# Will this change to a Trainium2 kernel pass its check?

The kernel runs 3 model parts in a row (fastc, vitl, phimoe) on the 8 cores of one Trainium2 chip. It is written with Tile and Bass and kept as a source tree under src/, which a build step joins into one file. The check builds it, runs it in the instruction-level simulator with the race detector on, and compares the outputs with a reference. The source before the change passes.

## The change

~~~diff
--- a/src/common/consts.py
+++ b/src/common/consts.py
@@ -13,7 +13,7 @@
     for base in (0, 64):
         nc.vector.memset(kit.first[base : base + 1, :], 1.0)
     kit.scratch = zone.tile("scratch", [1, 1], F32)
-    kit.groups = Groups(kit, "small")
+    kit.groups, kit.pool_groups = Groups(kit, "small"), Groups(kit, "pool", 4)
     kit.power = zone.tile("power", [P, 1], F32)
     nc.vector.memset(kit.power[:], -0.5)
 def signed_swap(kit, zone, half, name):
@@ -57,11 +57,8 @@
         moves = []
         for start, rows, vector, width, col in self.parts:
             moves.append((self.raw[start : start + rows, col : col + width], flat(vector).rearrange("(n w) -> n w", w=width)))
-        if engine is self.kit.nc.gpsimd:
-            for dst, src in moves:
-                engine.dma_start(out=dst, in_=src)
-        else:
-            self.kit.groups.load(engine, moves, [self.raw])
+        groups = self.kit.pool_groups if engine is self.kit.nc.gpsimd else self.kit.groups
+        groups.load(engine, moves, [self.raw])
         return self
     def turn(self):
         kit = self.kit
--- a/src/fastc/layer.py
+++ b/src/fastc/layer.py
@@ -24,7 +24,7 @@
     env.mask = halo_mask(kit, const)
     return env
 def prepare_columns(kit, env, const, temp):
-    env.more = columns(kit).load(const, temp, 2, kit.nc.scalar)
+    env.more = columns(kit).load(const, temp, 2, kit.nc.gpsimd)
 def prepare_qkv(kit, env, const, temp):
     nc, ins = kit.nc, kit.ins
     env.rotation = Rotation(kit, const, temp, 3)
@@ -45,10 +45,10 @@
 def run(kit, env, prepare_others, turn_others):
     arena = kit.arena
     def behind():
+        env.first.turn()
         prepare_columns(kit, env, arena.const, arena.right)
         prepare_qkv(kit, env, arena.const, arena.right)
-        interleave(kit, env, arena.right)
-    hooks = (env.first.turn, behind)
+    hooks = (behind, lambda: interleave(kit, env, arena.right))
     warm(kit, 25, 7, "start")
     load_table(kit, Act.Silu)
     env.cols = env.first
--- a/src/fastc/load.py
+++ b/src/fastc/load.py
@@ -22,7 +22,7 @@
                 moves.append((t[:], src[bass.ds(first, n), :]))
                 self.raw[name, part], self.four[name, part] = t, temp.tile(f"{name}4_{part}", [n, 4, 32], BF)
             setattr(self, name, zone.tile(name, [P, C.OWN], BF))
-        kit.groups.load(kit.nc.scalar, moves, list(self.raw.values()))
+        kit.pool_groups.load(kit.nc.gpsimd, moves, list(self.raw.values()))
     def turn(self):
         nc, ident = self.kit.nc, self.kit.ident
         for k, name in enumerate(("cos", "sin")):
--- a/src/vitl/layer.py
+++ b/src/vitl/layer.py
@@ -32,11 +32,11 @@
     start(kit, env, x, arena.left.restart())
     steps = beside(x)
     full = arena.ring.tile("y1_full", [P, 8, C.D], BF, at=8 * 1024)
-    mlp(kit, env, arena.left, arena.keep, steps, lambda y1, cols: publish_y1(kit, full, y1, cols))
-def publish_y1(kit, full, y1, cols):
-    nc = kit.nc
+    mlp(kit, env, arena.left, arena.keep, steps, lambda y1, half: publish_y1(kit, full, y1, half))
+def publish_y1(kit, full, y1, half):
+    nc, cols = kit.nc, slice(half * 512, (half + 1) * 512)
     rows = kit.outs[1][:, :].rearrange("(r p) c -> p r c", p=P)
     nc.sync.dma_start(out=rows[:, 0, cols], in_=y1[:, cols])
     store = lambda: nc.sync.dma_start(out=rows[:, 1:8, cols], in_=full[:, 1:8, cols])
-    collect(kit, [(lambda r: full[:, r, cols], full[:, :, cols], y1[:, cols])], then=store, engines=(POOL, SP), stream=f"y1{cols.start}")
+    collect(kit, [(lambda r: full[:, r, cols], full[:, :, cols], y1[:, cols])], then=store, engines=(POOL, SP), stream=f"y1{half}")
 
--- a/src/vitl/mlp.py
+++ b/src/vitl/mlp.py
@@ -2,10 +2,9 @@
 from src.common.base import BF, F32, P, Act, Alu
 from src.common.norm import normed
 from src.vitl import config as C
-NORM, PRE, OUT, QUARTERS = (2, 3), (4, 5, 6), (0, 1), (1, 4)
+NORM, PRE, OUT = (2, 3), (4, 5, 6), (0, 1)
 ALL = slice(0, P)
 LAG = 2
-EARLY = 8
 def start(kit, env, x, zone):
     nc, cols = kit.nc, env.cols
     env.h = normed(kit, zone, NORM, [lambda: x[:]], [[(ALL, ALL, ALL)]], P, C.KC, lambda c: cols("g_m", c), lambda c: cols("b_m", c), C.EPS, "vm", idle=((12, 7),))
@@ -14,19 +13,18 @@
     nc.gpsimd.tensor_scalar(out=env.bias[:], in0=twice[:, bass.ds(kit.pid * 4, 32)], scalar1=C.SLOPE, scalar2=None, op0=Alu.mult)
     env.xb = zone.tile("vm_xb", [P, C.D], F32)
     nc.vector.tensor_tensor(out=env.xb[:], in0=x[:], in1=env.b_down[:], op=Alu.add)
-def mlp(kit, env, zone, keep, beside, part_done):
+def mlp(kit, env, zone, keep, beside, half_done):
     nc, stream, arena = kit.nc, env.stream, kit.arena
     y1 = keep.tile("y1", [P, C.D], BF, at=12 * 1024)
     hid = zone.tile("vm_hid", [P, 32, P], BF)
     ys = [arena.bank(f"vm_y{s}", [P, 512], F32, OUT[s]) for s in range(2)]
-    def down(out, m, half, cols=slice(0, 512), first=0):
+    def down(m, half):
         w = stream.get(f"v{'lr'[half]}{m // 8 * 2}")[:].rearrange("p (k n) -> p k n", k=8)
-        nc.tensor.matmul(out, lhsT=hid[:, m, :], rhs=w[:, m % 8, cols], start=m == first, stop=m == (EARLY - 1 if half and not first else 31))
-    def add(out, y, to):
-        nc.vector.scalar_tensor_tensor(out=out, in0=y, scalar=1.0 / C.SLOPE, in1=env.xb[:, to], op0=Alu.mult, op1=Alu.add)
-    def finish(y, to):
-        add(y1[:, to], y, to)
-        part_done(y1, to)
+        nc.tensor.matmul(ys[half][:], lhsT=hid[:, m, :], rhs=w[:, m % 8, :], start=m == 0, stop=m == 31)
+    def finish(half):
+        part = slice(half * 512, (half + 1) * 512)
+        nc.vector.scalar_tensor_tensor(out=y1[:, part], in0=ys[half][:], scalar=1.0 / C.SLOPE, in1=env.xb[:, part], op0=Alu.mult, op1=Alu.add)
+        half_done(y1, half)
     with kit.tc.manual_schedule(engines={kit.PE}):
         for m in range(32 + LAG):
             if m < 32:
@@ -36,13 +34,11 @@
                     nc.tensor.matmul(pre[:], lhsT=up[:, c, (m % 4) * P : (m % 4 + 1) * P], rhs=env.h[:, c, :], start=c == 0, stop=c == C.KC - 1)
                 nc.scalar.activation(out=hid[:, m, :], in_=pre[:], func=Act.Silu, scale=C.SLOPE, bias=env.bias[:, m : m + 1])
             if m >= LAG:
-                down(ys[0][:], m - LAG, 0)
-                if m - LAG < EARLY:
-                    down(ys[1][:], m - LAG, 1)
+                down(m - LAG, 0)
+                if m - LAG < 8:
+                    down(m - LAG, 1)
             for step in beside.get(m, ()) if m < 32 else ():
                 step()
-            if m - LAG == EARLY - 1:
-                add(env.xb[:, 512:], ys[1][:], slice(512, 1024))
             if m % 4 == 3 and m >= 7:
                 stream.done(f"vu{(m - 4) // 4}")
             if m >= LAG and (m - LAG) % 8 == 7:
@@ -52,14 +48,12 @@
             stream.refill()
         stream.done("vu7")
         stream.refill()
-        finish(ys[0][:], slice(0, 512))
-        for i in range(2):
-            y = arena.bank(f"vm_q{i}", [P, 256], F32, QUARTERS[i])
-            for m in range(EARLY, 32):
-                down(y[:], m, 1, slice(256 * i, 256 * i + 256), EARLY)
-                for step in beside.get(25 + m, ()) if not i else ():
-                    step()
-            finish(y[:], slice(512 + 256 * i, 768 + 256 * i))
+        finish(0)
+        for m in range(8, 32):
+            down(m, 1)
+            for step in beside.get(25 + m, ()):
+                step()
+        finish(1)
         for step in beside[64]:
             step()
 
~~~

## Review

The diff adds kit.pool_groups, a second Groups built as "pool" with a third argument 4, and sends loads through it. This grep for the class and its users asks where Groups is defined and which lines over src load or reach either object.

~~~text
$ grep -rnE 'Groups|groups|pool_groups' src
src/common/rank0.py:2:from concourse.replica_groups import get_cc_xor_peer_info
src/common/rank0.py:11:    with tc.collective(replica_groups=GROUP, sems=len(sets), shared_outs=wholes, alternate_barrier_sems=True, stream=stream) as cc:
src/common/project.py:1:def down(kit, groups, lhs, rhs, chunks, bias=None, between=None):
src/common/project.py:3:    for i, group in enumerate(groups):
src/common/consts.py:4:from src.common.group import Groups
src/common/consts.py:16:    kit.groups = Groups(kit, "small")
src/common/consts.py:64:            self.kit.groups.load(engine, moves, [self.raw])
src/common/exchange.py:9:    with tc.collective(replica_groups=GROUP, sems=len(sets), shared_outs=[move[0] for moves in sets for move in moves]) as cc:
src/common/group.py:1:class Groups:
src/fastc/attn.py:43:    groups = [[(y0[:], C.ALL)], [(y1[:], slice(P, C.WIN))]]
src/fastc/attn.py:44:    down(kit, groups, lambda c, part: window[:, c, part], lambda c: wo[:, c, :], 8, env.rows["o"][:])
src/fastc/ffn.py:34:    groups = [[(ys[t][rows, :], part) for rows, part in parts[t]] for t in range(2)]
src/fastc/ffn.py:35:    down(kit, groups, lambda c, part: hid[:, c, part], lambda c: wd[c // 8][:, c % 8, :], 16, env.rows[name][:])
src/fastc/load.py:25:        kit.groups.load(kit.nc.scalar, moves, list(self.raw.values()))
~~~

The class is at src/common/group.py line 1; the loads through it are consts.py line 64 and fastc/load.py line 25. This read follows that hit and asks how many semaphores a Groups holds and how it rotates them.

~~~text
$ cat -n src/common/group.py | sed -n '1,60p'
1	class Groups:
2	    def __init__(self, kit, name, n=2):
3	        self.kit, self.name, self.n, self.count = kit, name, n, 0
4	        self.sems = [kit.tc.alloc_semaphore(f"{name}{i}") for i in range(n)]
5	    def load(self, engine, moves, tiles):
6	        sem, done = self.sems[self.count % self.n], {}
7	        self.count += 1
8	        with self.kit.tc.tile_critical(name=f"{self.name}_{self.count}", done=done):
9	            for dst, src in moves:
10	                engine.dma_start(out=dst, in_=src).then_inc(sem, 16)
11	            done[(sem, 16 * len(moves))] = tiles
~~~

The grep placed the constructor at src/common/consts.py line 16 and the load at line 64. This read asks what surrounds them: what the columns class allocates, in which zones, and what turn() does with the raw tile.

~~~text
$ cat -n src/common/consts.py | sed -n '1,80p'
1	import math
2	from concourse.masks import make_identity
3	from src.common.base import BF, F32, P, Alu, flat, row
4	from src.common.group import Groups
5	def constants(kit):
6	    nc, zone = kit.nc, kit.arena.const
7	    kit.ident = zone.tile("ident", [P, P], BF)
8	    make_identity(nc, kit.ident[:])
9	    kit.ones = zone.tile("ones", [P, 512], BF)
10	    nc.vector.memset(kit.ones[:], 1.0)
11	    kit.first = zone.tile("first", [P, P], BF)
12	    nc.vector.memset(kit.first[:], 0.0)
13	    for base in (0, 64):
14	        nc.vector.memset(kit.first[base : base + 1, :], 1.0)
15	    kit.scratch = zone.tile("scratch", [1, 1], F32)
16	    kit.groups = Groups(kit, "small")
17	    kit.power = zone.tile("power", [P, 1], F32)
18	    nc.vector.memset(kit.power[:], -0.5)
19	def signed_swap(kit, zone, half, name):
20	    nc = kit.nc
21	    out = zone.tile(name, [P, P], BF)
22	    for base in range(0, P, 2 * half):
23	        lo, hi = slice(base, base + half), slice(base + half, base + 2 * half)
24	        nc.vector.tensor_scalar(out=out[:, lo], in0=kit.ident[:, hi], scalar1=-1.0, scalar2=None, op0=Alu.mult)
25	        nc.vector.tensor_copy(out[:, hi], kit.ident[:, lo])
26	    return out
27	def zero_rows(kit, zone, name, n):
28	    t = zone.tile(name, [P, n], BF)
29	    kit.nc.vector.memset(t[:], 0.0)
30	    return t
31	def load_bias(kit, zone, name, vector, engine):
32	    t = zero_rows(kit, zone, name, math.prod(vector.shape))
33	    engine.dma_start(out=t[0:1, :], in_=row(vector))
34	    return t
35	def load_row(kit, zone, name, vector, engine):
36	    t = zone.tile(name, [1, math.prod(vector.shape)], BF)
37	    engine.dma_start(out=t[:], in_=row(vector))
38	    return t
39	def load_column(kit, zone, name, vector, engine):
40	    t = zone.tile(name, [math.prod(vector.shape), 1], BF)
41	    engine.dma_start(out=t[:], in_=vector[:].unsqueeze(1))
42	    return t
43	class Columns:
44	    def __init__(self, kit, name):
45	        self.kit, self.name, self.parts, self.n, self.at = kit, name, [], 0, {}
46	    def add(self, key, vector, width=P, col=0, same_rows=False):
47	        rows = math.prod(vector.shape) // width
48	        start = self.parts[-1][0] if same_rows else self.n
49	        self.parts.append((start, rows, vector, width, col))
50	        if not same_rows:
51	            self.at[key] = self.n
52	            self.n += rows
53	        return self
54	    def load(self, zone, temp, bank, engine):
55	        self.raw = temp.tile(self.name + "_raw", [self.n, P], BF)
56	        self.tile, self.bank = zone.tile(self.name, [P, self.n], F32), bank
57	        moves = []
58	        for start, rows, vector, width, col in self.parts:
59	            moves.append((self.raw[start : start + rows, col : col + width], flat(vector).rearrange("(n w) -> n w", w=width)))
60	        if engine is self.kit.nc.gpsimd:
61	            for dst, src in moves:
62	                engine.dma_start(out=dst, in_=src)
63	        else:
64	            self.kit.groups.load(engine, moves, [self.raw])
65	        return self
66	    def turn(self):
67	        kit = self.kit
68	        turned = kit.arena.bank(self.name + "_turned", [P, self.n], F32, self.bank)
69	        kit.nc.tensor.matmul(turned[:], lhsT=self.raw[:], rhs=kit.ident[0 : self.n, 0 : self.n], start=True, stop=True)
70	        kit.nc.vector.tensor_copy(self.tile[:], turned[:])
71	        return self
72	    def __call__(self, key, k=0):
73	        j = self.at[key] + k
74	        return self.tile[:, j : j + 1]
~~~

Each Groups rotates n semaphores (group.py line 6) and hands a count of 16 per move to tile_critical as done (line 11); before the change, consts.py lines 60-62 bypass it on gpsimd. This grep follows Columns.load and Rotation, and asks how many loads over src reach each rotation and on which engine.

~~~text
$ grep -rnE '\.load\(|Rotation\(|Columns\(|columns\(|\.turn\b|prepare_columns|prepare_qkv|\.pool_queue|tile_critical|alloc_semaphore|prepare_others|turn_others' src
src/vitl/layer.py:14:    env.cols = columns(kit).load(const, temp, 7, nc.gpsimd)
src/vitl/weights.py:21:def columns(kit):
src/vitl/weights.py:22:    c = Columns(kit, "vcols")
src/schedule.py:28:        y0, rest, publish = fastc.run(kit, env, prepare, lambda: [other.cols.turn() for other in others])
src/common/flow.py:14:        self.sems = {name: kit.tc.alloc_semaphore(f"{prefix}_{name}") for name in names}
src/common/stream.py:12:        self.sems = [kit.tc.alloc_semaphore(f"stream{i}") for i in range(FLIGHTS)]
src/common/stream.py:26:        with kit.tc.tile_critical(name=f"load{self.next}", done=done):
src/common/consts.py:64:            self.kit.groups.load(engine, moves, [self.raw])
src/common/attend.py:26:    with tc.tile_critical(name=n, done=done):
src/common/attend.py:56:            f.turn.up(inst)
src/common/attend.py:115:                f.turn.wait(nc.scalar, turns)
src/common/group.py:4:        self.sems = [kit.tc.alloc_semaphore(f"{name}{i}") for i in range(n)]
src/common/group.py:8:        with self.kit.tc.tile_critical(name=f"{self.name}_{self.count}", done=done):
src/phimoe/layer.py:16:    env.cols = columns(kit).load(const, temp, 6, nc.gpsimd)
src/phimoe/layer.py:69:        26: [attn.turn],
src/phimoe/weights.py:19:def columns(kit):
src/phimoe/weights.py:20:    c = Columns(kit, "pcols")
src/fastc/layer.py:20:    env.first = first_columns(kit).load(const, temp, 0, kit.nc.scalar)
src/fastc/layer.py:26:def prepare_columns(kit, env, const, temp):
src/fastc/layer.py:27:    env.more = columns(kit).load(const, temp, 2, kit.nc.scalar)
src/fastc/layer.py:28:def prepare_qkv(kit, env, const, temp):
src/fastc/layer.py:30:    env.rotation = Rotation(kit, const, temp, 3)
src/fastc/layer.py:45:def run(kit, env, prepare_others, turn_others):
src/fastc/layer.py:48:        prepare_columns(kit, env, arena.const, arena.right)
src/fastc/layer.py:49:        prepare_qkv(kit, env, arena.const, arena.right)
src/fastc/layer.py:51:    hooks = (env.first.turn, behind)
src/fastc/layer.py:58:    qkv(kit, env, x, arena.left.restart(), lambda: (env.more.turn(), env.rotation.turn(), set_half_bias(kit, env)))
src/fastc/layer.py:63:    prepare_others()
src/fastc/layer.py:69:        turn_others()
src/fastc/weights.py:19:def _columns(kit, name, keys):
src/fastc/weights.py:20:    c = Columns(kit, name)
src/fastc/weights.py:24:def first_columns(kit):
src/fastc/weights.py:25:    return _columns(kit, "f1cols", ("g_f1", "b_f1", "b_f1up"))
src/fastc/weights.py:26:def columns(kit):
src/fastc/weights.py:27:    return _columns(kit, "fcols", ("g_a", "b_a", "g_c", "b_c", "b_pw1", "g_dw", "b_dw", "g_f2", "b_f2", "b_f2up", "taps"))
src/fastc/load.py:25:        kit.groups.load(kit.nc.scalar, moves, list(self.raw.values()))
~~~

The same group.py line 8 relies on tile_critical with done. This grep asks where the library defines it.

~~~text
$ grep -rnE 'tile_critical|done_sem|critical_done|done: ' lib/concourse
(library or docs, not printed)
~~~

The load grep shows four loads bound for kit.pool_groups: vitl/layer.py 14, phimoe/layer.py 16, fastc/layer.py 27 and the Rotation's load; only fastc/layer.py 20 stays on kit.groups, however many times each runs. The library grep pointed to tile_rust.pyi line 849; this read asks what tile_critical with done demands of engine, count and semaphore.

~~~text
$ cat -n lib/concourse/tile_rust.pyi | sed -n '820,899p'
(library or docs, not printed)
~~~

The tile_critical contract decides whether the pool loads stay ordered. fastc/layer.py lines 45-69, shown by the load grep, hold the moved turn and the hooks; this read asks what memory and banks these steps use and in which order they are traced.

~~~text
$ cat -n src/fastc/layer.py | sed -n '1,80p'
1	from src.common.base import BF, F32, P, Act, Alu, Env, row
2	from src.common.consts import load_bias, load_column, load_row, signed_swap, zero_rows
3	from src.common.late import Late, ready
4	from src.common.rank0 import collect
5	from src.common.warm import load_table, spread_row, warm
6	from src.fastc import config as C
7	from src.fastc.attn import attention, start_mixed
8	from src.fastc.conv import conv
9	from src.fastc.ffn import ffn
10	from src.fastc.final import final
11	from src.fastc.load import Rotation, diagonals, halo_mask, load_x
12	from src.fastc.qkv import interleave, qkv, start_qkv
13	from src.fastc.weights import columns, first_columns
14	PARTS = [[(C.ALL, C.ALL)], [(slice(0, C.N1), slice(P, C.WIN))]]
15	OWN_PARTS = [[(C.ALL, C.ALL)], [(C.TO_A, slice(120, C.OWN))]]
16	def begin(kit, stream, const, temp, keep):
17	    env = Env()
18	    env.stream = stream
19	    env.x = [ready(x) for x in load_x(kit, temp)]
20	    env.first = first_columns(kit).load(const, temp, 0, kit.nc.scalar)
21	    env.rows = {"f1": load_bias(kit, kit.arena.rows, "row_f1", kit.ins["fastc_b_f1down"], kit.nc.scalar)}
22	    start_qkv(kit, env, keep)
23	    env.swap = signed_swap(kit, const, 32, "swap32")
24	    env.mask = halo_mask(kit, const)
25	    return env
26	def prepare_columns(kit, env, const, temp):
27	    env.more = columns(kit).load(const, temp, 2, kit.nc.scalar)
28	def prepare_qkv(kit, env, const, temp):
29	    nc, ins = kit.nc, kit.ins
30	    env.rotation = Rotation(kit, const, temp, 3)
31	    env.row_qk = zero_rows(kit, kit.arena.rows, "row_qk", 2 * C.D)
32	    both = env.row_qk[0:1, :].rearrange("p (h t e) -> p h t e", t=2, e=C.E)
33	    for t, name in enumerate("qk"):
34	        nc.gpsimd.dma_start(out=both[:, :, t, :], in_=row(ins["fastc_b_" + name]).rearrange("p (h e) -> p h e", e=C.E))
35	def prepare(kit, env, const, temp):
36	    nc, ins = kit.nc, kit.ins
37	    for key, name in (("f2", "b_f2down"), ("o", "b_o"), ("pw2", "b_pw2"), ("pw1", "b_pw1")):
38	        env.rows[key] = load_bias(kit, kit.arena.rows, "row_" + key, ins["fastc_" + name], nc.gpsimd)
39	    env.rows["g_out"], env.rows["b_out"] = (load_row(kit, temp, "row_" + n, ins["fastc_" + n], nc.gpsimd) for n in ("g_out", "b_out"))
40	    env.bv = load_column(kit, const, "fbv", ins["fastc_b_v"], nc.gpsimd)
41	def set_half_bias(kit, env):
42	    env.half_bias = kit.arena.const.tile("half_bias", [P, C.KC], F32)
43	    at = env.cols.at["b_pw1"] + C.KC
44	    kit.nc.vector.tensor_scalar(out=env.half_bias[:], in0=env.cols.tile[:, at : at + C.KC], scalar1=0.5, scalar2=None, op0=Alu.mult)
45	def run(kit, env, prepare_others, turn_others):
46	    arena = kit.arena
47	    def behind():
48	        prepare_columns(kit, env, arena.const, arena.right)
49	        prepare_qkv(kit, env, arena.const, arena.right)
50	        interleave(kit, env, arena.right)
51	    hooks = (env.first.turn, behind)
52	    warm(kit, 25, 7, "start")
53	    load_table(kit, Act.Silu)
54	    env.cols = env.first
55	    x = ffn(kit, env, "f1", env.x, C.WINDOW, C.WIN, PARTS, arena.left, arena.keep, hooks)
56	    env.stream.done("qk")
57	    env.cols = env.more
58	    qkv(kit, env, x, arena.left.restart(), lambda: (env.more.turn(), env.rotation.turn(), set_half_bias(kit, env)))
59	    env.stream.refill(upto=18)
60	    prepare(kit, env, arena.const, arena.keep)
61	    env.diag = diagonals(kit, arena.right.restart(), env.cols)
62	    start_mixed(kit, env, arena.right)
63	    prepare_others()
64	    def meanwhile():
65	        load_table(kit, Act.Silu)
66	        for n, bank in (("g_out", 2), ("b_out", 3)):
67	            setattr(env, n, arena.rows.tile("f" + n, [P, C.D], BF))
68	            spread_row(kit, getattr(env, n)[:], env.rows[n], bank, n)
69	        turn_others()
70	    x = attention(kit, env, x, arena.left.restart(), arena.right, meanwhile)
71	    x = conv(kit, env, x, arena.left.restart(), arena.keep.restart())
72	    x = ffn(kit, env, "f2", x, C.OWNED, C.OWN, OWN_PARTS, arena.right.restart(), arena.keep)
73	    env.stream.refill()
74	    y0 = final(kit, env, 0, x[0](), arena.left.restart(), arena.keep)
75	    rest = Late(C.TO_A.stop, lambda: final(kit, env, 1, x[1](), arena.keep, arena.keep))
76	    return y0, rest, lambda: publish(kit, y0, rest())
77	def publish(kit, b, a):
78	    nc = kit.nc
79	    full = nc.dram_tensor("y0_full", [C.T, C.D], BF)
80	    out = kit.outs[0]
~~~

For tile_critical the stub shows a signature and no rule on reused counts. In fastc/layer.py the new behind() would turn first, then load columns and rotation, before interleave. The load grep also showed phimoe/layer.py line 69 placing steps at numbered positions, as mlp's beside does; which steps stand at which positions while mlp now keeps ys[1] in bank 1 throughout?

~~~text
$ cat -n src/phimoe/layer.py | sed -n '1,80p'
1	from src.common.base import BF, F32, P, Alu, Env
2	from src.common.consts import load_row, signed_swap
3	from src.phimoe import config as C
4	from src.phimoe.attn import Attention
5	from src.phimoe.finish import Finish
6	from src.phimoe.last import Last
7	from src.phimoe.norm import Norm
8	from src.phimoe.qkv import Qkv
9	from src.phimoe.weights import columns
10	from src.vitl.config import SLOPE
11	from concourse import bass
12	def prepare(kit, stream, const, temp):
13	    nc, ident = kit.nc, kit.ident
14	    env = Env()
15	    env.stream = stream
16	    env.cols = columns(kit).load(const, temp, 6, nc.gpsimd)
17	    env.swap = signed_swap(kit, const, 64, "swap64")
18	    own = temp.tile("p_own32", [64, C.MINE], F32)
19	    nc.vector.reduce_sum(out=own[:], in_=ident[0:64, 0:64].rearrange("p (b g) -> p b g", g=C.G), axis=kit.X)
20	    env.own = const.tile("p_own", [64, C.MINE], BF)
21	    nc.vector.tensor_copy(env.own[:], own[:])
22	    env.mean, env.ones32 = const.tile("p_mean", [P, P], BF), const.tile("p_ones32", [C.B, P], F32)
23	    nc.gpsimd.memset(env.mean[:], 1.0 / 1024)
24	    nc.gpsimd.memset(env.ones32[:], 1.0)
25	    env.ident32 = const.tile("p_ident32", [C.B, C.B], F32)
26	    nc.gpsimd.tensor_copy(env.ident32[:], ident[0 : C.B, 0 : C.B])
27	    flags, flag = temp.tile("p_flags", [P, 8], F32), const.tile("p_flag", [P, 1], F32)
28	    nc.gpsimd.memset(flags[:], 0.0)
29	    nc.gpsimd.memset(flags[:, 7:8], 1.0)
30	    nc.gpsimd.tensor_copy(flag[:], flags[:, bass.ds(kit.pid, 1)])
31	    env.only7, env.flag_row = const.tile("p_only7", [P, C.B], BF), const.tile("p_flag_row", [1, C.B], BF)
32	    nc.gpsimd.tensor_scalar(out=env.only7[:], in0=ident[:, P - C.B :], scalar1=flag[:], scalar2=None, op0=Alu.mult)
33	    nc.gpsimd.tensor_scalar(out=env.flag_row[:], in0=kit.ones[0:1, 0 : C.B], scalar1=flag[0:1, :], scalar2=None, op0=Alu.mult)
34	    row = load_row(kit, temp, "p_row_down", kit.ins["vitl_b_down"], nc.gpsimd)
35	    env.row17 = const.tile("p_row17", [1, 1024], BF)
36	    nc.gpsimd.tensor_scalar(out=env.row17[:], in0=row[:], scalar1=SLOPE, scalar2=None, op0=Alu.mult)
37	    return env
38	def turn_keys(kit, env):
39	    nc = kit.nc
40	    env.keys = kit.arena.rows.restart().tile("p_keys", [P, C.MINE, C.S + 1], BF)
41	    past = env.stream.get("kpast")[:].rearrange("p (n e) -> p n e", e=P)
42	    for i in range(C.MINE // 2):
43	        out = kit.arena.bank(f"kt{i}", [P, 2, C.S], F32, (2, 3, 4, 5, 0, 1)[i % 6])
44	        for k in range(2):
45	            for s in range(2):
46	                nc.tensor.matmul(out[:, k, s * P : (s + 1) * P], lhsT=past[:, 4 * i + 2 * k + s, :], rhs=kit.ident[:], start=True, stop=True)
47	        nc.vector.tensor_copy(env.keys[:, 2 * i : 2 * i + 2, 0 : C.S], out[:])
48	    env.stream.done("kpast")
49	def beside_mlp(kit, env, vit, x):
50	    arena = kit.arena
51	    low, big, small = arena.right.part(0, 10 * 1024), arena.right.part(14 * 1024, 8 * 1024), arena.keep.part(0, 8 * 1024)
52	    late = arena.right.part(10 * 1024, 4 * 1024)
53	    keys, env.y1 = env.keys, low.tile("l_y1", [P, 8, C.B], BF)
54	    last, norm, qkv = Last(kit, env, vit, big, small), Norm(kit, env, small), Qkv(kit, env, small)
55	    attn, end = Attention(kit, env, late, small), Finish(kit, env, big, small)
56	    return {
57	        0: [lambda: last.send(vit.h, x)],
58	        2: [attn.clear, end.clear],
59	        8: [last.up],
60	        10: [last.down],
61	        15: [last.total],
62	        16: [norm.center],
63	        17: [norm.scale],
64	        19: [norm.apply],
65	        20: [lambda: qkv.project(norm.h, range(0, 3))],
66	        21: [lambda: qkv.project(norm.h, range(3, 5)), lambda: qkv.value(norm.h)],
67	        22: [lambda: qkv.rotate(keys, attn.diagonal())],
68	        23: [lambda: attn.scores(keys)],
69	        26: [attn.turn],
70	        27: [lambda: attn.mix(qkv.v)],
71	        29: [lambda: end.product(attn.mixed, range(0, 8))],
72	        30: [lambda: end.product(attn.mixed, range(8, 16)), end.send],
73	        64: [end.total],
74	    }
~~~

The hooks tuple goes to ffn (fastc/layer.py line 55) and mlp banks come from arena.bank. This grep over src asks which lines use hooks and how bank places a tile.

~~~text
$ grep -rnE 'hooks|\bbank\(|bank=|def bank|bank, |between|OUT\b|PRE\b|NORM\b|BANKS?\b' src
src/vitl/mlp.py:5:NORM, PRE, OUT, QUARTERS = (2, 3), (4, 5, 6), (0, 1), (1, 4)
src/vitl/mlp.py:11:    env.h = normed(kit, zone, NORM, [lambda: x[:]], [[(ALL, ALL, ALL)]], P, C.KC, lambda c: cols("g_m", c), lambda c: cols("b_m", c), C.EPS, "vm", idle=((12, 7),))
src/vitl/mlp.py:21:    ys = [arena.bank(f"vm_y{s}", [P, 512], F32, OUT[s]) for s in range(2)]
src/vitl/mlp.py:34:                pre = arena.bank(f"vm_pre{m}", [P, P], F32, PRE[m % 3])
src/vitl/mlp.py:57:            y = arena.bank(f"vm_q{i}", [P, 256], F32, QUARTERS[i])
src/vitl/attn.py:7:OUT = (0, 1)
src/vitl/attn.py:31:        y = kit.arena.bank(f"vo_y{s}", [P, 512], F32, OUT[s])
src/vitl/qkv.py:6:NORM, QK, V = 0, (1, 2, 3, 4), (5, 6)
src/vitl/qkv.py:13:    turned = kit.arena.bank("v_zt", [P, C.HALF, P], F32, NORM)
src/vitl/qkv.py:20:def qkv(kit, env, y0, zone, keep, between):
src/vitl/qkv.py:30:            out = arena.bank(f"{n}ps{m}", [P, P], F32, QK[i % 4])
src/vitl/qkv.py:40:    between()
src/vitl/qkv.py:44:        out = arena.bank(f"vps{s}", [P, 512], F32, V[s])
src/common/norm.py:4:BANK = 512
src/common/norm.py:28:def normed(kit, zone, banks, tiles, picks, width, chunks, gain, bias, eps, name, func=Act.Identity, idle=(), hooks=(), works=(), last=None):
src/common/norm.py:31:    turned = [kit.arena.bank(f"{name}_t{i}", [128, half, width], F32, b) for i, b in enumerate(banks)]
src/common/norm.py:32:    assert half * width <= BANK
src/common/norm.py:44:        if t < len(hooks):
src/common/norm.py:45:            hooks[t]()
src/common/warm.py:2:def warm(kit, n, bank, name):
src/common/warm.py:3:    scratch = kit.arena.bank("warm_" + name, [P, 512], F32, bank)
src/common/warm.py:8:def spread_row(kit, out, row, bank, name):
src/common/warm.py:10:    ps = kit.arena.bank("spread_" + name, [P, n], F32, bank)
src/common/arena.py:5:BANK = 2 * KB
src/common/arena.py:34:    def bank(self, name, shape, dtype, bank):
src/common/arena.py:35:        return self.psum.tile(list(shape), dtype, name=name, offset=bank * BANK)
src/common/arena.py:36:    def banks(self, name, shape, dtype, numbers):
src/common/arena.py:37:        return [self.bank(f"{name}{i}", shape, dtype, n) for i, n in enumerate(numbers)]
src/common/project.py:1:def down(kit, groups, lhs, rhs, chunks, bias=None, between=None):
src/common/project.py:4:        if i == 1 and between:
src/common/project.py:5:            between()
src/common/consts.py:54:    def load(self, zone, temp, bank, engine):
src/common/consts.py:68:        turned = kit.arena.bank(self.name + "_turned", [P, self.n], F32, self.bank)
src/common/attend.py:15:    out, turned = arena.bank(n + "_out", [P, 512], F32, 6), arena.bank(n + "_turn", [P, 512], F32, 7)
src/common/attend.py:16:    back = turned if heads == 2 else arena.bank(n + "_back", [P, 512], F32, 2)
src/common/attend.py:31:                nc.tensor.matmul(bank, lhsT=kit.ones[:, 0:P], rhs=kit.ones[:, 0 : bank.shape[1]], start=True, stop=True)
src/phimoe/norm.py:11:        mean = kit.arena.bank("n_mean", [P, C.B], F32, MEAN)
src/phimoe/norm.py:20:        var = kit.arena.bank("n_var", [C.B, 1], F32, VAR)
src/phimoe/norm.py:31:        spread = kit.arena.bank("n_spread", [P, C.B], F32, SPREAD)
src/phimoe/layer.py:43:        out = kit.arena.bank(f"kt{i}", [P, 2, C.S], F32, (2, 3, 4, 5, 0, 1)[i % 6])
(80 lines in all)
~~~

The layer lines place phimoe steps at 0 to 30 of mlp's loop and end.total at 64, but bank numbers are constants held elsewhere (MEAN, VAR, SPREAD in phimoe/norm.py); hooks[t]() fires per tile at norm.py 44-45. Which bank number does each phimoe step use, bank 1 above all?

~~~text
$ grep -rnE '^[A-Z][A-Z0-9_, ]* = |\.banks?\(|^    def |ACC|BANK' src/phimoe
src/phimoe/norm.py:4:MEAN, VAR, SPREAD = 3, 7, 2
src/phimoe/norm.py:5:KC = 8
src/phimoe/norm.py:7:    def __init__(self, kit, env, zone):
src/phimoe/norm.py:9:    def center(self):
src/phimoe/norm.py:11:        mean = kit.arena.bank("n_mean", [P, C.B], F32, MEAN)
src/phimoe/norm.py:18:    def scale(self):
src/phimoe/norm.py:20:        var = kit.arena.bank("n_var", [C.B, 1], F32, VAR)
src/phimoe/norm.py:28:    def apply(self):
src/phimoe/norm.py:31:        spread = kit.arena.bank("n_spread", [P, C.B], F32, SPREAD)
src/phimoe/config.py:1:B, D, E, S, G = 32, 2048, 128, 256, 4
src/phimoe/config.py:2:KC = D // 128
src/phimoe/config.py:3:MINE = 16
src/phimoe/config.py:4:EPS = 1e-6
src/phimoe/config.py:5:SCALE = 0.088388348
src/phimoe/layer.py:43:        out = kit.arena.bank(f"kt{i}", [P, 2, C.S], F32, (2, 3, 4, 5, 0, 1)[i % 6])
src/phimoe/last.py:5:UP, DOWN, TOTAL = 2, 3, 2
src/phimoe/last.py:6:KC = 8
src/phimoe/last.py:8:    def __init__(self, kit, env, vit, big, small):
src/phimoe/last.py:10:    def send(self, h, x):
src/phimoe/last.py:18:    def up(self):
src/phimoe/last.py:21:        pre = kit.arena.bank("l_pre", [P, 4, C.B], F32, UP)
src/phimoe/last.py:28:    def down(self):
src/phimoe/last.py:31:        out = kit.arena.bank("l_down", [P, KC, C.B], F32, DOWN)
src/phimoe/last.py:44:    def total(self):
src/phimoe/last.py:46:        out = kit.arena.bank("l_total", [P, KC, C.B], F32, TOTAL)
src/phimoe/attn.py:4:ROWS = C.MINE * C.G
src/phimoe/attn.py:5:SCORES, TURN, NEW, MIX = 3, 7, 2, 3
src/phimoe/attn.py:7:    def __init__(self, kit, env, zone, more):
src/phimoe/attn.py:10:    def clear(self):
src/phimoe/attn.py:12:    def diagonal(self):
src/phimoe/attn.py:15:    def scores(self, keys):
src/phimoe/attn.py:17:        s = kit.arena.bank("p_s", [ROWS, C.S + 1], F32, SCORES)
src/phimoe/attn.py:31:    def turn(self):
src/phimoe/attn.py:33:        turned = kit.arena.bank("p_pt", [P, 2, ROWS], F32, TURN)
src/phimoe/attn.py:36:        spread = kit.arena.bank("p_newps", [C.MINE, ROWS], F32, NEW)
src/phimoe/attn.py:41:    def mix(self, v):
src/phimoe/attn.py:44:        out, new = kit.arena.bank("p_mixps", [P, ROWS], F32, MIX), kit.arena.bank("p_mixnew", [P, ROWS], F32, NEW)
src/phimoe/finish.py:4:OUT, SUM, Y = 2, 3, (2, 7, 4, 5)
src/phimoe/finish.py:5:N = C.MINE
src/phimoe/finish.py:7:    def __init__(self, kit, env, big, zone):
(56 lines in all)
~~~

In the lines shown, phimoe constants name banks 2, 3, 4, 5 and 7; phimoe/qkv.py constants were not shown. norm.py lines 44-45 fire hooks[t] for each tile, and the change moves the column and rotation loads from hook 1 to hook 0, behind the turn; interleave stays in hook 1. What stands before, between and after those two hooks, and does something read the turned columns first?

~~~text
$ cat -n src/common/norm.py | sed -n '26,82p'
26	    else:
27	        engine.tensor_scalar(out=out, in0=in_, scalar1=gain, scalar2=bias, op0=Alu.mult, op1=Alu.add)
28	def normed(kit, zone, banks, tiles, picks, width, chunks, gain, bias, eps, name, func=Act.Identity, idle=(), hooks=(), works=(), last=None):
29	    nc = kit.nc
30	    half = chunks // 2
31	    turned = [kit.arena.bank(f"{name}_t{i}", [128, half, width], F32, b) for i, b in enumerate(banks)]
32	    assert half * width <= BANK
33	    h = zone.tile(name + "_h", [128, chunks, width], BF)
34	    def empty(t, cols):
35	        for k in range(half):
36	            for i in range(2):
37	                c = i * half + k
38	                engine = nc.vector if i and func is Act.Identity else nc.scalar
39	                affine(kit, last if t and last else engine, h[:, c, cols], turned[i][:, k, cols], gain(c), bias(c), func)
40	    for t, tile in enumerate(tiles):
41	        x = tile()
42	        z = zone.tile(f"{name}_z{t}", [x.shape[0], chunks * 128], BF)
43	        normalize(kit, zone, x, z[:], eps, f"{name}{t}", nc.scalar if t and not last else None)
44	        if t < len(hooks):
45	            hooks[t]()
46	        if t < len(idle):
47	            warm(kit, *idle[t], f"{name}{t}")
48	        for c in range(chunks):
49	            for part, tokens, cols in picks[t]:
50	                nc.tensor.matmul(turned[c // half][:, c % half, cols], lhsT=z[part, c * 128 : (c + 1) * 128], rhs=kit.ident[part, tokens], start=True, stop=True)
51	        empty(t, picks[t][0][2])
52	        if t < len(works):
53	            works[t](h)
54	    return h
~~~

The stub line 849 left open what a done critical on the GpSimd queue waits for, which decides whether vitl, phimoe, rotation and more loads are ordered. This grep of docs asks what rules stand there for tile_critical, done, and a GpSimd DMA that increments a semaphore.

~~~text
$ grep -rnE 'tile_critical|done=|[Gg]p[Ss]imd DMA|DMA.*then_inc' docs
(library or docs, not printed)
~~~

norm.py answered the hook question: hook 0 runs before the first transposes and empty(), so the turn stays ahead of readers. The docs (02-tile.md, Critical sections) say done= counts start at section entry. Item 8 there wants the semaphore of a GpSimd DMA free of other increments, not listed within For_i, If, Switch or block, and with a total over all sections of no more than 65,535. Open: banks of phimoe/qkv.py, the schedule's surroundings, collect's streams. Does the changed kernel pass its check?

## Verdict

1. The change moves four loads to pool_groups on GpSimd, issues two of them from hook 0, and keeps ys[1] as one bank 1 accumulator instead of an early part and two quarters.
2. Before, Tile ordered vcols and pcols, and small ordered the others. Now group.py 6-11 gives done= counts. The load sites are vitl/layer.py 14, phimoe/layer.py 16, fastc/layer.py 27 and load.py 25: four loads on four semaphores if each runs once. schedule.py was not read, so a surrounding loop or branch is open, likely absent.
3. norm.py 43-51: hook 0 precedes the transposes and empty(), so env.first is turned before gain is used. The allocation order in arena.right stays columns, rotation, interleave, which closes the question of offsets.
4. more and rotation are turned later, in qkv (fastc/layer.py 58), after their loads.
5. Bank 1 now stays live through the beside steps from 2 to 56. Printed phimoe constants are 2, 3 and 7 in last, norm and attn, and 2, 3, 7, 4, 5 in finish; PRE is 4, 5, 6. phimoe/qkv.py's banks were not shown: open, and the risk that weighs most. A step there in bank 1 would wait on ys[1] and deadlock; likely it uses 2, 3 or 7.
6. The sum xb + y/SLOPE covers chunks 0-31 once, with start at 0 and stop at 31. Publishing uses two collectives; rank0.py was not read beyond its grep line, so that is open but likely sound.

Forecast: passes.

## The check

~~~text
tile_stack_fastc_vitl_phimoe.py: 38 modules, 1519 lines
Relative error of output 0 in the simulator: 3.740e-03
Relative error of output 1 in the simulator: 4.559e-03
Relative error of output 2 in the simulator: 5.979e-03
1 passed
~~~

## What the pass rests on

The check passed with errors near 4e-03 to 6e-03. The verdict left phimoe/qkv.py's banks open; this grep turns to env.first.turn(), which the change puts inside behind(). Which lines of src/fastc pass hooks to normed, name its gain and bias, and read env.cols or env.first?

~~~text
$ grep -rnE 'hooks|normed\(|env\.first|env\.cols|cols\(|def behind' src/fastc
src/fastc/layer.py:20:    env.first = first_columns(kit).load(const, temp, 0, kit.nc.scalar)
src/fastc/layer.py:43:    at = env.cols.at["b_pw1"] + C.KC
src/fastc/layer.py:44:    kit.nc.vector.tensor_scalar(out=env.half_bias[:], in0=env.cols.tile[:, at : at + C.KC], scalar1=0.5, scalar2=None, op0=Alu.mult)
src/fastc/layer.py:47:    def behind():
src/fastc/layer.py:48:        env.first.turn()
src/fastc/layer.py:51:    hooks = (behind, lambda: interleave(kit, env, arena.right))
src/fastc/layer.py:54:    env.cols = env.first
src/fastc/layer.py:55:    x = ffn(kit, env, "f1", env.x, C.WINDOW, C.WIN, PARTS, arena.left, arena.keep, hooks)
src/fastc/layer.py:57:    env.cols = env.more
src/fastc/layer.py:61:    env.diag = diagonals(kit, arena.right.restart(), env.cols)
src/fastc/conv.py:9:    nc, cols = kit.nc, env.cols
src/fastc/conv.py:42:    normed(kit, zone, NORM, [lambda t=t: t()[:] for t in tiles], C.WINDOW, C.WIN, C.KC, lambda c: cols("g_c", c), lambda c: cols("b_c", c), C.EPS, "gate", hooks=(lambda: None, first_u), works=(first, second), last=nc.scalar)
src/fastc/conv.py:48:    nc, cols, arena = kit.nc, env.cols, kit.arena
src/fastc/conv.py:57:    s = normed(kit, zone, NORM, taps, FROM_TAPS, 168, C.KC, lambda c: cols("g_dw", c), lambda c: cols("b_dw", c), C.EPS, "dw", func=Act.Silu, idle=((0, 7), (5, 7)))
src/fastc/ffn.py:7:def ffn(kit, env, name, tiles, picks, width, parts, zone, keep, hooks=()):
src/fastc/ffn.py:8:    nc, cols, stream, arena = kit.nc, env.cols, env.stream, kit.arena
src/fastc/ffn.py:10:    bias = lambda m: cols(f"b_{name}up", m)
src/fastc/ffn.py:29:    normed(kit, zone, NORM, [lambda t=t: t()[:] for t in tiles], picks, width, C.KC, lambda c: cols("g_" + name, c), lambda c: cols("b_" + name, c), C.EPS, name, hooks=hooks, works=(first, second), last=nc.vector)
src/fastc/load.py:48:        nc.vector.tensor_scalar(out=diag[:, k, :], in0=kit.ident[:], scalar1=cols("taps", k), scalar2=0.5, op0=Alu.mult, op1=Alu.mult)
src/fastc/qkv.py:52:    nc, cols = kit.nc, env.cols
src/fastc/qkv.py:63:    hooks, works = (behind, lambda: (turn(0), turn(1))), (first, second)
src/fastc/qkv.py:64:    normed(kit, zone, NORM, [lambda t=t: t()[:] for t in tiles], C.OWNED, C.OWN, C.KC, lambda c: cols("g_a", c), lambda c: cols("b_a", c), C.EPS, "qkv", hooks=hooks, works=works, last=nc.scalar)
~~~

The verdict's most weighty open point was the banks of phimoe/qkv.py beside mlp's bank 1 accumulator. This grep over that one file asks which bank numbers its project, value and rotate steps use.

~~~text
$ grep -rnE '^[A-Z]|bank|def ' src/phimoe/qkv.py
3:QK, V, OTHER = 3, 7, 2
4:N = C.MINE
6:    def __init__(self, kit, env, zone):
8:    def project(self, h, heads):
11:            self.both = kit.arena.bank("p_qk", [P, 5 * N], F32, QK)
18:    def value(self, h):
21:        out = kit.arena.bank("p_vps", [N, P], F32, V)
29:    def rotate(self, keys, spread):
31:        other = kit.arena.bank("p_other", [P, 5 * N], F32, OTHER)
~~~

The two greps answered both questions: ffn.py line 29 hands hooks to normed with gain and bias from cols, and phimoe/qkv.py line 3 names banks 3, 7 and 2, so bank 1 is not taken there. This try moves env.first.turn() from hook 0 to hook 1. Does norm.py line 51 then read unwritten columns?

The moved call env.first.turn() at fastc/layer.py line 48 must be traced no later than hook 0, since norm.py line 51 calls empty() for the first tile after that hook and the transposes, and takes gain and bias from the columns tile that turn() writes (consts.py line 67). Placed in hook 1, the turn is traced after the first tile's affine steps and ordered behind them as a later write, so those steps read SBUF that nothing has written, and the kernel should fail as a bad read.

~~~diff
--- a/src/fastc/layer.py
+++ b/src/fastc/layer.py
@@ -45,10 +45,9 @@
 def run(kit, env, prepare_others, turn_others):
     arena = kit.arena
     def behind():
-        env.first.turn()
         prepare_columns(kit, env, arena.const, arena.right)
         prepare_qkv(kit, env, arena.const, arena.right)
-    hooks = (behind, lambda: interleave(kit, env, arena.right))
+    hooks = (behind, lambda: (env.first.turn(), interleave(kit, env, arena.right)))
     warm(kit, 25, 7, "start")
     load_table(kit, Act.Silu)
     env.cols = env.first
~~~

Bad read: the check should report an uninitialized read of the f1cols tile by an activation or tensor_scalar of f1's normed, in the simulator and likely on every core, before outputs are compared.

~~~text
tile_stack_fastc_vitl_phimoe.py: 38 modules, 1518 lines
E   concourse.bass_interp.DeadlockException: Deadlock detected!
E   Tile w14_738 (needed by I-5025, InstRemoteWaitInc from src/common/stream.py:26) is waiting for a slot of tag 'offset=24576 bytes=8192 bufs=1 align_bytes=32' of pool 'sbuf' (bufs=1); all of that tag's slots are held by w0_162.
E   Tile w15_743 (needed by I-5030, InstRemoteWaitInc from src/common/stream.py:26) is waiting for a slot of tag 'offset=32768 bytes=8192 bufs=1 align_bytes=32' of pool 'sbuf' (bufs=1); all of that tag's slots are held by w1_167.
E   Tile w16_748 (needed by I-5035, InstRemoteWaitInc from src/common/stream.py:26) is waiting for a slot of tag 'offset=40960 bytes=8192 bufs=1 align_bytes=32' of pool 'sbuf' (bufs=1); all of that tag's slots are held by w2_172.
E   Tile w17_753 (needed by I-5040, InstRemoteWaitInc from src/common/stream.py:26) is waiting for a slot of tag 'offset=49152 bytes=8192 bufs=1 align_bytes=32' of pool 'sbuf' (bufs=1); all of that tag's slots are held by w3_177.
E   Tile w19_1846 (needed by I-5098, InstRemoteWaitInc from src/common/stream.py:26) is waiting for a slot of tag 'offset=65536 bytes=8192 bufs=1 align_bytes=32' of pool 'sbuf' (bufs=1); all of that tag's slots are held by w5_188.
E   Tile w20_1851 (needed by I-5103, InstRemoteWaitInc from src/common/stream.py:26) is waiting for a slot of tag 'offset=73728 bytes=8192 bufs=1 align_bytes=32' of pool 'sbuf' (bufs=1); all of that tag's slots are held by w6_194.
E   Tile w21_1856 (needed by I-5108, InstRemoteWaitInc from src/common/stream.py:26) is waiting for a slot of tag 'offset=81920 bytes=8192 bufs=1 align_bytes=32' of pool 'sbuf' (bufs=1); all of that tag's slots are held by w7_200.
E   Tile w22_2107 (needed by I-5113, InstRemoteWaitInc from src/common/stream.py:26) is waiting for a slot of tag 'offset=90112 bytes=8192 bufs=1 align_bytes=32' of pool 'sbuf' (bufs=1); all of that tag's slots are held by w8_205.
E   Tile w23_2112 (needed by I-5118, InstRemoteWaitInc from src/common/stream.py:26) is waiting for a slot of tag 'offset=98304 bytes=8192 bufs=1 align_bytes=32' of pool 'sbuf' (bufs=1); all of that tag's slots are held by w9_210.
E   Tile w24_2118 (needed by I-5123, InstRemoteWaitInc from src/common/stream.py:26) is waiting for a slot of tag 'offset=106496 bytes=8192 bufs=1 align_bytes=32' of pool 'sbuf' (bufs=1); all of that tag's slots are held by w10_717.
E   Tile w25_2124 (needed by I-5128, InstRemoteWaitInc from src/common/stream.py:26) is waiting for a slot of tag 'offset=114688 bytes=8192 bufs=1 align_bytes=32' of pool 'sbuf' (bufs=1); all of that tag's slots are held by w11_723.
E   Tile w26_2385 (needed by I-5134, InstRemoteWaitInc from src/common/stream.py:26) is waiting for a slot of tag 'offset=122880 bytes=8192 bufs=1 align_bytes=32' of pool 'sbuf' (bufs=1); all of that tag's slots are held by w12_728.
E   Tile w27_2391 (needed by I-5139, InstRemoteWaitInc from src/common/stream.py:26) is waiting for a slot of tag 'offset=131072 bytes=8192 bufs=1 align_bytes=32' of pool 'sbuf' (bufs=1); all of that tag's slots are held by w13_733.
E   Tile f1cols_turned_405 (needed by I-406, InstMatmult from src/common/consts.py:66) is waiting for a slot of tag 'offset=0 bytes=2048 bufs=1 align_bytes=32' of pool 'psum' (bufs=1); all of that tag's slots are held by f1_t0_243.
E   Tile w32_3492 (needed by I-5204, InstRemoteWaitInc from src/common/stream.py:26) is waiting for a slot of tag 'offset=57344 bytes=8192 bufs=1 align_bytes=32' of pool 'sbuf' (bufs=1); all of that tag's slots are held by w18_1538.
E   If the tiles on a line above must be live at the same time, raise bufs= for their tag or give some of them another tag.
E   If tiles on the same bytes must be live at the same time, give one of them other bytes, for example with offset= or a larger ring window.
Core 0 deadlocked waiting for tile slot w14_738 (space=SB, bytes=1048576, tag=Some("offset=24576 bytes=8192 bufs=1 align_bytes=32_sbuf_95")) in I-5025
Core 0 deadlocked waiting for tile slot w15_743 (space=SB, bytes=1048576, tag=Some("offset=32768 bytes=8192 bufs=1 align_bytes=32_sbuf_95")) in I-5030
Core 0 deadlocked waiting for tile slot w16_748 (space=SB, bytes=1048576, tag=Some("offset=40960 bytes=8192 bufs=1 align_bytes=32_sbuf_95")) in I-5035
Core 0 deadlocked waiting for tile slot w17_753 (space=SB, bytes=1048576, tag=Some("offset=49152 bytes=8192 bufs=1 align_bytes=32_sbuf_95")) in I-5040
Core 0 deadlocked waiting for tile slot w19_1846 (space=SB, bytes=1048576, tag=Some("offset=65536 bytes=8192 bufs=1 align_bytes=32_sbuf_95")) in I-5098
Core 0 deadlocked waiting for tile slot w20_1851 (space=SB, bytes=1048576, tag=Some("offset=73728 bytes=8192 bufs=1 align_bytes=32_sbuf_95")) in I-5103
Core 0 deadlocked waiting for tile slot w21_1856 (space=SB, bytes=1048576, tag=Some("offset=81920 bytes=8192 bufs=1 align_bytes=32_sbuf_95")) in I-5108
Core 0 deadlocked waiting for tile slot w22_2107 (space=SB, bytes=1048576, tag=Some("offset=90112 bytes=8192 bufs=1 align_bytes=32_sbuf_95")) in I-5113
Core 0 deadlocked waiting for tile slot w23_2112 (space=SB, bytes=1048576, tag=Some("offset=98304 bytes=8192 bufs=1 align_bytes=32_sbuf_95")) in I-5118
Core 0 deadlocked waiting for tile slot w24_2118 (space=SB, bytes=1048576, tag=Some("offset=106496 bytes=8192 bufs=1 align_bytes=32_sbuf_95")) in I-5123
Core 0 deadlocked waiting for tile slot w25_2124 (space=SB, bytes=1048576, tag=Some("offset=114688 bytes=8192 bufs=1 align_bytes=32_sbuf_95")) in I-5128
Core 0 deadlocked waiting for tile slot w26_2385 (space=SB, bytes=1048576, tag=Some("offset=122880 bytes=8192 bufs=1 align_bytes=32_sbuf_95")) in I-5134
Core 0 deadlocked waiting for tile slot w27_2391 (space=SB, bytes=1048576, tag=Some("offset=131072 bytes=8192 bufs=1 align_bytes=32_sbuf_95")) in I-5139
Core 0 deadlocked waiting for tile slot f1cols_turned_405 (space=PSUM, bytes=262144, tag=Some("offset=0 bytes=2048 bufs=1 align_bytes=32_psum_98")) in I-406
Core 0 deadlocked waiting for tile slot w32_3492 (space=SB, bytes=1048576, tag=Some("offset=57344 bytes=8192 bufs=1 align_bytes=32_sbuf_95")) in I-5204
(cores stuck: [0]; every core's waits and its program are in check.log)
1 failed
~~~

## Why

The changed kernel passed with env.first.turn() in hook 0, which norm.py line 45 calls before the first tile's transposes (line 50) write f1_t0. The turn uses PSUM bank 0 (fastc/layer.py line 20). In hook 1 it follows those transposes, while the second tile's transposes and affine steps, traced later, still use f1_t0. The build then deadlocked: f1cols_turned waited for the slot at offset 0, held by f1_t0. That bears out the turn's position; no run isolates bank 1 or the pool semaphores.

The try's forecast of a bad read slipped by weighing the columns tile alone: the turn also needs the slot that f1_t0 holds, so Tile's scheduler stopped the build.

In these runs the kernel passed with env.first.turn() in the first tile's hook, and the build deadlocked with it in the second tile's hook.

Read before the verdict: src/common/group.py:1-60, src/common/consts.py:1-80, lib/concourse/tile_rust.pyi:820-899, src/fastc/layer.py:1-80, src/phimoe/layer.py:1-80, src/common/norm.py:26-82.
